# Will this change to a Trainium2 kernel pass its check?

The kernel runs 3 model parts in a row (ast, owsm, falcon3) on the 8 cores of one Trainium2 chip. It is written with Tile and Bass and kept as a source tree under src/, which a build step joins into one file. The check builds it, runs it in the instruction-level simulator with the race detector on, and compares the outputs with a reference. The source before the change passes.

## The change

~~~diff
--- a/src/ast/config.py
+++ b/src/ast/config.py
@@ -4,8 +4,7 @@
 EXCHANGES = 8
 G_A, B_A, B_O, G_M, B_M, B_DOWN, B_UP, B_Q, ROWS = 0, 12, 24, 36, 48, 60, 72, 78, 84
 ROW_LOADS = 13
-QKV, UP, O, DOWN, LOADS = 0, 3, 5, 9, 12
-FIRST_LOAD = 1
+QKV, UP, DOWN, O = ((1, 3), (13, 3)), ((4, 2), (16, 2)), ((6, 3), (26, 3)), ((9, 4), (29, 4))
 def bias_col(layer, part):
     return 6 * layer + part
 
--- a/src/ast/layer.py
+++ b/src/ast/layer.py
@@ -2,8 +2,6 @@
 from src.ast import enter
 from src.common import attention, exchange, fold, local, mlp, norm, project, residual, stream, warm
 from src.common.kit import AF, EXP_SET
-def wait_loads(k, engine, layer, first, count):
-    stream.landed(k, engine, cfg.FIRST_LOAD + cfg.LOADS * layer + first, count)
 def _qkv(k, layer):
     t = k.t
     at, g = cfg.bias_col(layer, 0), cfg.G_A + 6 * layer
@@ -16,14 +14,14 @@
     if i == 0:
         k.pe.wait_ge(k.s.pick, layer + 1)
     else:
-        wait_loads(k, k.pe, layer, cfg.UP, 2)
+        stream.landed(k, k.pe, *cfg.UP[layer])
     b = (cfg.B_A, cfg.B_M)[i] + 6 * layer
     fold.products(k, (_qkv, _up)[i](k, layer)[0], cfg.TILES, 3, k.t.vec0b[:, b:b + 6], bank)
 def fold_finish(k, layer, i, bank):
     w, gain, own, out = (_qkv, _up)[i](k, layer)
     fold.finish(k, w, cfg.TILES, 3, gain, own, out, bank, 2 * layer + i)
 def pick(k, layer, pid):
-    wait_loads(k, k.dve, layer, cfg.QKV, 3)
+    stream.landed(k, k.dve, *cfg.QKV[layer])
     enter.pick(k, layer, pid)
 def center(k, layer, c, half):
     at = 4 * layer + 2 * half + c + 1
@@ -69,7 +67,7 @@
 def between(k, layer, before, beside):
     s = k.s
     e = cfg.EXCHANGES * layer
-    wait_loads(k, k.pe, layer, cfg.O, 4)
+    stream.landed(k, k.pe, *cfg.O[layer])
     k.pe.wait_ge(s.mix, 5 * layer + 5)
     before()
     k.pe.wait_ge(s.arr[e + 2], 16)
@@ -96,7 +94,7 @@
     mlp.up(k, c, getattr(t, f"a{layer}_up"), (t.ag0, t.ag1)[c], cfg.TILES, cfg.HIDDEN, AF.Gelu_apprx_tanh, t.bias[:, at:at + 3],
            cfg.EXCHANGES * layer + 4 + c, 6 * layer + 3 * c)
     if c == 0:
-        wait_loads(k, k.pe, layer, cfg.DOWN, 3)
+        stream.landed(k, k.pe, *cfg.DOWN[layer])
         k.pe.wait_ge(s.norm[1], 14 * layer + 14)
         k.pe.wait_ge(s.fin, (7, 11)[layer])
         for engine in (k.act, k.dve):
--- a/src/ast/plan.py
+++ b/src/ast/plan.py
@@ -27,8 +27,9 @@
     out = [(t.stage[:, :, i, :], ins["ast_w_" + name][layer].rearrange("(f p) c -> p f c", p=128)) for i, name in enumerate("qkv")]
     up_rows, down_rows = (ins["ast_w_" + name][layer].rearrange("(f p) c -> p f c", p=128) for name in ("up", "down"))
     out += [(up[:, i:i + 3, :], up_rows[:, i:i + 3, :]) for i in (0, 3)]
+    out += [(down[:, i, :], down_rows[:, i, :]) for i in range(3)]
     for i in (0, 2):
         out.append((o[:, 2 * i:2 * i + 4:2, :], rows_o[0:128, i:i + 2, :]))
         out.append((o[0:64, 2 * i + 1:2 * i + 4:2, :], rows_o[128:192, i:i + 2, :]))
-    return out + [(down[:, i, :], down_rows[:, i, :]) for i in range(3)]
+    return out
 
--- a/src/owsm/config.py
+++ b/src/owsm/config.py
@@ -5,8 +5,7 @@
 TAPS, MERGE_TAPS, F3_G, ROWS2 = 0, 40, 88, 104
 ROW_LOADS = 12 + 2 + 3 + 2 + 1 + 1
 QKV_BIAS, IN_BIAS, MUP_BIAS = 12, 15, 17
-FIRST_LOAD = 25
-QKV, IN, POS, MUP, MDOWN, OUT, O, MERGE, LOADS = 0, 3, 5, 7, 9, 11, 19, 27, 43
+O, QKV, IN, POS, MUP, MDOWN, OUT, MERGE = (18, 8), (33, 3), (36, 2), (38, 2), (40, 2), (42, 2), (44, 8), (52, 16)
 NORM, BRANCH, MIX, NORM_M, SUMS = 17, 19, 21, 23, 25
 RES, XB = 8, 10
 ACC = BRES = 8
--- a/src/owsm/layer.py
+++ b/src/owsm/layer.py
@@ -1,10 +1,9 @@
-from src.common import attention, mlp, norm, outlet, project, residual, warm
+from src.common import attention, mlp, norm, outlet, project, residual, stream, warm
 from src.common.kit import AF, EXP_SET, OP, own
 from src.falcon3 import config as f3_cfg
 from src.falcon3 import enter as f3
 from src.owsm import att, branch, conv, merge, setup
 from src.owsm import config as cfg
-from src.owsm.setup import wait_loads
 def enter(k, c, bank, sums_exchange):
     t, s = k.t, k.s
     mlp.sums(k, c, 6, bank, sums_exchange)
@@ -42,23 +41,23 @@
         if step in (7, 8):
             conv.convolve(k, step - 7)
         if step in (9, 10):
-            wait_loads(k, k.pe, cfg.OUT, 8)
+            stream.landed(k, k.pe, *cfg.OUT)
             conv.output(k, step - 9)
         if step == 11:
             conv.merge_conv(k, 1, 0, 7, 0, ((s.loc, 2), (s.dg, 3)))
         if step == 12:
             conv.merge_conv(k, 1, 1, 7, 1, ((s.wa, 1),))
-    wait_loads(k, k.dve, cfg.POS, 2)
+    stream.landed(k, k.dve, *cfg.POS)
     bias = t.bias[:, cfg.QKV_BIAS + 2:cfg.QKV_BIAS + 3]
     attention.attention(k, bias, cfg.UNITS, cfg.QIN + 2, cfg.KIN + 4, cfg.VIN + 1,
                         lambda i: t.mixs[:, 513 - 128 * i:641 - 128 * i], {5: lambda: att.send(k)}, t.hank, beside)
 def merge_branches(k):
     t, s = k.t, k.s
-    wait_loads(k, k.pe, cfg.MERGE, 16)
+    stream.landed(k, k.pe, *cfg.MERGE)
     k.pe.wait_ge(s.mix, cfg.UNITS // 2 + 5)
     k.pe.wait_ge(s.wa, 2)
     merge.product(k, 1)
-    wait_loads(k, k.pe, cfg.O, 8)
+    stream.landed(k, k.pe, *cfg.O)
     for r in range(2):
         att.output(k, r)
     for r in range(2):
@@ -74,7 +73,7 @@
     t, s = k.t, k.s
     if c == 0:
         k.pe.wait_ge(s.fin, 14)
-        wait_loads(k, k.pe, cfg.MDOWN, 2)
+        stream.landed(k, k.pe, *cfg.MDOWN)
     mlp.up(k, c, t.o_mup, (t.og0, t.og1)[c], cfg.TILES, cfg.HIDDEN, AF.Silu, t.bias[:, cfg.MUP_BIAS:cfg.MUP_BIAS + 2], cfg.NORM_M + c, cfg.UP + 2 * c)
     if c == 0:
         k.pe.wait_ge(s.norm[1], cfg.NORM0 + 14)
--- a/src/owsm/plan.py
+++ b/src/owsm/plan.py
@@ -24,16 +24,18 @@
     mine = flags[bass.ds(pid, 1), :]
     out.append((t.edge[:], bass.AP(mine.tensor, mine.offset, [[0, 128], [1, 4]])))
     return out
+def _split(k, dst, name, order, step):
+    src = k.ins["owsm_" + name][:, :].rearrange("(f p) c -> p f c", p=128)
+    return [(dst[:, i:i + step, :], src[:, i:i + step, :]) for i in order]
+def early(k):
+    return _split(k, k.t.o_o, "w_o", range(8), 1)
 def loads(k):
     ins, t = k.ins, k.t
-    tiles = lambda name: ins["owsm_" + name][:, :].rearrange("(f p) c -> p f c", p=128)
-    out = [(t.o_qkv[:, :, i * 128:(i + 1) * 128], tiles("w_" + name)) for i, name in enumerate("qkv")]
-    split = lambda dst, name, order, step: [(dst[:, i:i + step, :], tiles(name)[:, i:i + step, :]) for i in order]
-    out += split(t.o_in, "w_in", (0, 4), 4)
+    out = [(t.o_qkv[:, :, i * 128:(i + 1) * 128], ins["owsm_w_" + name][:, :].rearrange("(f p) c -> p f c", p=128)) for i, name in enumerate("qkv")]
+    out += _split(k, t.o_in, "w_in", (0, 4), 4)
     for h in range(2):
         row = ins["owsm_pos_bias"][h:h + 1, :]
         out.append((t.hank[:, h, :], bass.AP(row.tensor, row.offset, [[1, 128], [1, 1152]])))
-    out += split(t.o_mup, "w_mup", (0, 4), 4) + split(t.o_mdown, "w_mdown", (0, 1), 1)
-    out += split(t.o_out, "w_out", range(8), 1) + split(t.o_o, "w_o", range(8), 1)
-    return out + split(t.o_merge, "w_merge", (*range(8, 16), *range(8)), 1)
+    out += _split(k, t.o_mup, "w_mup", (0, 4), 4) + _split(k, t.o_mdown, "w_mdown", (0, 1), 1)
+    return out + _split(k, t.o_out, "w_out", range(8), 1) + _split(k, t.o_merge, "w_merge", (*range(8, 16), *range(8)), 1)
 
--- a/src/owsm/setup.py
+++ b/src/owsm/setup.py
@@ -1,8 +1,6 @@
 from src.common import fold, stream, vectors
 from src.common.kit import OP
 from src.owsm import config as cfg
-def wait_loads(k, engine, first, count):
-    stream.landed(k, engine, cfg.FIRST_LOAD + first, count)
 def columns(k, bank, row_loads, v0):
     t, s = k.t, k.s
     k.pe.wait_ge(s.rows, 16 * row_loads)
@@ -20,17 +18,17 @@
 def _parts(k, which):
     t = k.t
     return {
-        4: (t.o_qkv, 3, cfg.G_A, cfg.B_A, cfg.B_Q, cfg.QKV_BIAS, cfg.QKV, 3),
-        5: (t.o_in, 2, cfg.G_G, cfg.B_G, cfg.B_IN, cfg.IN_BIAS, cfg.IN, 2),
-        6: (t.o_mup, 2, cfg.G_M, cfg.B_M, cfg.B_MUP, cfg.MUP_BIAS, cfg.MUP, 2),
+        4: (t.o_qkv, 3, cfg.G_A, cfg.B_A, cfg.B_Q, cfg.QKV_BIAS, cfg.QKV),
+        5: (t.o_in, 2, cfg.G_G, cfg.B_G, cfg.B_IN, cfg.IN_BIAS, cfg.IN),
+        6: (t.o_mup, 2, cfg.G_M, cfg.B_M, cfg.B_MUP, cfg.MUP_BIAS, cfg.MUP),
     }[which]
 def fold_products(k, which, bank):
-    w, parts, _, bias, _, _, first, count = _parts(k, which)
-    wait_loads(k, k.pe, first, count)
+    w, parts, _, bias, _, _, loads = _parts(k, which)
+    stream.landed(k, k.pe, *loads)
     fold.products(k, w, cfg.TILES, parts, k.t.vec1b[:, bias:bias + 8], bank)
 def fold_finish(k, which, bank):
     t = k.t
-    w, parts, gain, _, own, out, _, _ = _parts(k, which)
+    w, parts, gain, _, own, out, _ = _parts(k, which)
     fold.finish(k, w, cfg.TILES, parts, t.vec1[:, gain:gain + 8], t.vec1[:, own:own + parts], t.bias[:, out:out + parts], bank, which)
 def diagonals(k):
     t = k.t
--- a/src/schedule.py
+++ b/src/schedule.py
@@ -106,11 +106,11 @@
     mlp = ("hid", "psrc*")
     return (
         every(*small, *heads, *own, *mlp, "pdst*", "vec*", "edge", "bmask", "rows*", "an*", "ag*", "mixs0", "mixs1", "mixg0", "mixg1", "xrow", "stage",
-              "yrow", "a0_*", "a1_*", "on*", "og*", "mixs", "bsrc", "diag", "hank", "o_qkv", "o_in", "o_mup", "o_mdown", "o_out", "o_o"),
+              "yrow", "a0_*", "a1_*", "on*", "og*", "mixs", "bsrc", "diag", "hank", "o_qkv", "o_in", "o_mup", "o_mdown", "o_o"),
         every(*small, *heads, "edge", "bmask", "vec2", "yrow", "og*", "mixs", "mixg", "bsrc", "bdst", "cg", "gu", "gated", "pair", "gstat", "wpair",
-              "hank", "diag", "mdiag", "o_qkv", "o_in", "o_out", "o_merge", "f_gu0", "f_gu1") + [k.y0[:, :]],
+              "hank", "diag", "mdiag", "o_qkv", "o_in", "o_out", "o_merge", "f_gu0") + [k.y0[:, :]],
         every(*small, *own, *mlp, "vec1b", "edge", "bmask", "on*", "og*", "mixg", "pair", "wpair", "mdiag", "o_o", "o_merge", "o_mup", "o_mdown",
-              "f_gu2", "f_gu3", "f_part", "f_got", "f_tile", "f_y"),
+              "f_gu*", "f_part", "f_got", "f_tile", "f_y"),
         every("ident", "ones", "vec2", "eps", "ps", "x", "xb", "pdst*", "psrc*", "yrow", "f_y", "f_h", "f_sq", "f_log", "f_rms", "f_gate", "f_act", "f_up", "f_hid",
               "f_gu*", "f_down") + [k.y1[:, :]],
         every("ident", "ps", "f_hid", "f_down", "f_tile", "f_src", "f_dst", "f_fin", "f_row", "f_all"),
--- a/src/traffic.py
+++ b/src/traffic.py
@@ -5,30 +5,30 @@
 def ast(k, pid):
     sp, s = k.sp, k.s
     first, second, owsm = ast_plan.loads(k, 0), ast_plan.loads(k, 1), owsm_plan.loads(k)
-    nxt = stream.issue(k, ast_plan.x_load(k) + first[0:3], 0)
+    nxt = stream.issue(k, ast_plan.x_load(k) + first[0:5], 0)
     sp.wait_ge(s.arr[1], 16)
-    nxt = stream.issue(k, first[3:12], nxt)
+    nxt = stream.issue(k, first[5:12], nxt)
     sp.wait_ge(s.pick, 1)
-    nxt = stream.issue(k, second[0:9], nxt)
+    nxt = stream.issue(k, second[0:5] + owsm_plan.early(k), nxt)
     sp.wait_ge(s.arr[5], 16)
-    nxt = stream.issue(k, second[9:12] + owsm[0:5], nxt)
+    stream.issue_rows(k, sp, owsm_plan.rows(k, pid))
+    nxt = stream.issue(k, second[5:8], nxt)
     sp.wait_ge(s.arr[9], 16)
-    stream.issue_rows(k, sp, owsm_plan.rows(k, pid))
-    nxt = stream.issue(k, owsm[5:19], nxt)
-    sp.wait_ge(s.arr[13], 16)
-    return stream.issue(k, owsm[19:27], nxt)
+    return stream.issue(k, second[8:12] + owsm[0:11], nxt)
 def branches(k, nxt):
     sp, s = k.sp, k.s
     loads = owsm_plan.loads(k)
     sp.wait_ge(s.arr[18], 16)
-    nxt = stream.issue(k, loads[27:35], nxt)
+    nxt = stream.issue(k, loads[11:19], nxt)
     sp.wait_ge(s.arr[20], 16)
     sp.wait_ge(s.prj, 18)
-    nxt = stream.issue(k, loads[35:43] + f3_plan.gate_up(k, 0, 9), nxt)
+    nxt = stream.issue(k, loads[19:35] + f3_plan.gate_up(k, 0, 4), nxt)
     sp.wait_ge(s.arr[16], 16)
     return nxt
 def rest(k, nxt):
     sp, s = k.sp, k.s
+    sp.wait_ge(s.at, 2)
+    nxt = stream.issue(k, f3_plan.gate_up(k, 4, 9), nxt)
     sp.wait_ge(s.arr[24], 16)
     return stream.issue(k, f3_plan.gate_up(k, 9, 16), nxt)
 def gates(k, nxt):
~~~

## Review

The diff renumbers part of the weight loads, moves loads across the waits in src/traffic.py and changes the tile lists in src/schedule.py. Starting from the call stream.issue in the diff, where are the loads issued, counted and waited on, and do any users of FIRST_LOAD, wait_loads or landed remain outside the hunks?

~~~text
$ grep -rnE 'stream\.|def landed|def issue|FIRST_LOAD|wait_loads|cfg\.LOADS|s\.dma|s\.load|s\.stream|gate_up\(' src
src/traffic.py:8:    nxt = stream.issue(k, ast_plan.x_load(k) + first[0:3], 0)
src/traffic.py:10:    nxt = stream.issue(k, first[3:12], nxt)
src/traffic.py:12:    nxt = stream.issue(k, second[0:9], nxt)
src/traffic.py:14:    nxt = stream.issue(k, second[9:12] + owsm[0:5], nxt)
src/traffic.py:16:    stream.issue_rows(k, sp, owsm_plan.rows(k, pid))
src/traffic.py:17:    nxt = stream.issue(k, owsm[5:19], nxt)
src/traffic.py:19:    return stream.issue(k, owsm[19:27], nxt)
src/traffic.py:24:    nxt = stream.issue(k, loads[27:35], nxt)
src/traffic.py:27:    nxt = stream.issue(k, loads[35:43] + f3_plan.gate_up(k, 0, 9), nxt)
src/traffic.py:33:    return stream.issue(k, f3_plan.gate_up(k, 9, 16), nxt)
src/traffic.py:36:    stream.issue(k, f3_plan.down(k), nxt)
src/schedule.py:20:    k.s = sems.alloc(tc, stream.RING, ARRIVALS)
src/schedule.py:57:    stream.issue_rows(k, k.act, ast_plan.rows(k, pid))
src/common/stream.py:2:def issue(k, loads, first):
src/common/stream.py:8:def issue_rows(k, engine, loads):
src/common/stream.py:11:def landed(k, engine, first, count):
src/owsm/config.py:8:FIRST_LOAD = 25
src/owsm/layer.py:7:from src.owsm.setup import wait_loads
src/owsm/layer.py:45:            wait_loads(k, k.pe, cfg.OUT, 8)
src/owsm/layer.py:51:    wait_loads(k, k.dve, cfg.POS, 2)
src/owsm/layer.py:57:    wait_loads(k, k.pe, cfg.MERGE, 16)
src/owsm/layer.py:61:    wait_loads(k, k.pe, cfg.O, 8)
src/owsm/layer.py:77:        wait_loads(k, k.pe, cfg.MDOWN, 2)
src/owsm/setup.py:4:def wait_loads(k, engine, first, count):
src/owsm/setup.py:5:    stream.landed(k, engine, cfg.FIRST_LOAD + first, count)
src/owsm/setup.py:29:    wait_loads(k, k.pe, first, count)
src/ast/config.py:8:FIRST_LOAD = 1
src/ast/layer.py:5:def wait_loads(k, engine, layer, first, count):
src/ast/layer.py:6:    stream.landed(k, engine, cfg.FIRST_LOAD + cfg.LOADS * layer + first, count)
src/ast/layer.py:19:        wait_loads(k, k.pe, layer, cfg.UP, 2)
src/ast/layer.py:26:    wait_loads(k, k.dve, layer, cfg.QKV, 3)
src/ast/layer.py:72:    wait_loads(k, k.pe, layer, cfg.O, 4)
src/ast/layer.py:99:        wait_loads(k, k.pe, layer, cfg.DOWN, 3)
src/falcon3/gates.py:12:        stream.landed(k, k.pe, cfg.FIRST_LOAD, cfg.DOWN)
src/falcon3/down.py:10:        stream.landed(k, k.pe, cfg.FIRST_LOAD + cfg.DOWN, cfg.LOADS - cfg.DOWN)
src/falcon3/config.py:4:FIRST_LOAD = 68
src/falcon3/plan.py:9:def gate_up(k, lo, hi):
~~~

The list shows three routines in src/common/stream.py, with stream.RING in src/schedule.py line 20 and FIRST_LOAD = 68 in src/falcon3/config.py; the wait_loads users printed are the ones the diff replaces. From those lines: how do issue and landed map a load number to a semaphore and a count, and does issue itself wait when a ring semaphore is reused?

~~~text
$ cat -n src/common/stream.py | sed -n '1,40p'
1	RING = 12
2	def issue(k, loads, first):
3	    for i, (dst, src) in enumerate(loads, first):
4	        if i >= RING:
5	            k.sp.wait_ge(k.s.ring[i % RING], 16 * (i // RING))
6	        k.sp.dma_start(out=dst, in_=src).then_inc(k.s.ring[i % RING], 16)
7	    return first + len(loads)
8	def issue_rows(k, engine, loads):
9	    for dst, src in loads:
10	        engine.dma_start(out=dst, in_=src).then_inc(k.s.rows, 16)
11	def landed(k, engine, first, count):
12	    for i in range(first + max(0, count - RING), first + count):
13	        engine.wait_ge(k.s.ring[i % RING], 16 * (i // RING + 1))
~~~

The list shows src/schedule.py as the place where the semaphores are set up, and the diff edits its tile lists near line 106. From that hunk: how do the every lists bound the life of o_o, o_out and f_gu tiles?

~~~text
$ cat -n src/schedule.py | sed -n '40,119p'
40	    setup.masks(k)
41	    setup.fold_finish(k, 4, 7)
42	    setup.fold_finish(k, 5, 5)
43	    setup.diagonals(k)
44	def end_section(k, i):
45	    for engine in (k.pe, k.act, k.dve, k.pool):
46	        engine.drain().then_inc(k.s.end[i], 1)
47	def first_weights(k, pid):
48	    ast_layer.pick(k, 0, pid)
49	    k.pe.wait_ge(k.s.rows, 16 * ast_cfg.ROW_LOADS)
50	    vectors.to_columns(k, k.t.rows0, ast_cfg.ROWS, 3, k.t.vec0, k.t.vec0b, 0)
51	    for engine in (k.pe, k.dve, k.pool):
52	        engine.wait_ge(k.s.vec, 3)
53	    ast_layer.fold_products(k, 0, 0, 3)
54	    ast_layer.fold_finish(k, 0, 0, 3)
55	def start(k, pid, pid_dve):
56	    s = k.s
57	    stream.issue_rows(k, k.act, ast_plan.rows(k, pid))
58	    k.act.preload_act_table_set(EXP_SET)
59	    consts.write(k)
60	    ast_enter.clear(k)
61	    ast_enter.enter(k)
62	    for engine in (k.pe, k.act, k.dve, k.pool):
63	        engine.wait_ge(s.const, 4)
64	    ast_layer.layer(k, 0, lambda: first_weights(k, pid_dve), lambda: more_weights(k, pid_dve), lambda: second_products(k), lambda: second_weights(k))
65	    ast_layer.layer(k, 1, lambda: None, lambda: columns_of_owsm(k), lambda: products_of_owsm(k), lambda: prepare_owsm(k))
66	    owsm_layer.begin(k)
67	def gates(k):
68	    s = k.s
69	    k.pe.wait_ge(s.da, owsm_cfg.DOWN // 2 + 8)
70	    k.pe.wait_ge(s.dd, owsm_cfg.DOWN // 2 + 8)
71	    warm.warm(k, 0, 8)
72	    f3_enter.gain(k)
73	    owsm_layer.send_sums(k)
74	    f3_gates.product(k, 0)
75	    f3_enter.factor(k)
76	    k.act.preload_act_table(AF.Silu)
77	    f3_gates.product(k, 1)
78	    f3_gates.hidden(k, 0)
79	    f3_gates.product(k, 2)
80	    f3_gates.hidden(k, 1)
81	    owsm_layer.close_chunk(k, 0)
82	    f3_gates.product(k, 3)
83	    f3_gates.hidden(k, 2)
84	    owsm_layer.close_chunk(k, 1)
85	    owsm_layer.output(k)
86	    f3_gates.hidden(k, 3)
87	def finish(k):
88	    s = k.s
89	    for half in range(2):
90	        f3_down.partial(k, half)
91	    for half in range(2):
92	        f3_down.finish(k, half)
93	    for i in range(8):
94	        k.pool.wait_ge(s.sent[i], (64, 80, 64, 48, 64, 64, 48, 64)[i])
95	    k.pool.wait_ge(s.out, 32)
96	def store(k, out, rows):
97	    k.tc.no_sync_barrier()
98	    for i in range(0, out.shape[0], 80):
99	        k.sp.dma_start(out=out[i:i + 80], in_=rows[i:i + 80], max_dma_last_dim=2048)
100	    k.tc.no_sync_barrier()
101	def sections(k):
102	    every = lambda *names: arena.touched(k.t, *names)
103	    small = ("ident", "ones", "bias", "eps", "ps", "vec1")
104	    heads = ("sb", "nmax", "rsum", "rinv", "mixq", "q", "k", "v", "vt", "p", "pt")
105	    own = ("x", "c", "sq", "xb", "lnv", "rstd")
106	    mlp = ("hid", "psrc*")
107	    return (
108	        every(*small, *heads, *own, *mlp, "pdst*", "vec*", "edge", "bmask", "rows*", "an*", "ag*", "mixs0", "mixs1", "mixg0", "mixg1", "xrow", "stage",
109	              "yrow", "a0_*", "a1_*", "on*", "og*", "mixs", "bsrc", "diag", "hank", "o_qkv", "o_in", "o_mup", "o_mdown", "o_out", "o_o"),
110	        every(*small, *heads, "edge", "bmask", "vec2", "yrow", "og*", "mixs", "mixg", "bsrc", "bdst", "cg", "gu", "gated", "pair", "gstat", "wpair",
111	              "hank", "diag", "mdiag", "o_qkv", "o_in", "o_out", "o_merge", "f_gu0", "f_gu1") + [k.y0[:, :]],
112	        every(*small, *own, *mlp, "vec1b", "edge", "bmask", "on*", "og*", "mixg", "pair", "wpair", "mdiag", "o_o", "o_merge", "o_mup", "o_mdown",
113	              "f_gu2", "f_gu3", "f_part", "f_got", "f_tile", "f_y"),
114	        every("ident", "ones", "vec2", "eps", "ps", "x", "xb", "pdst*", "psrc*", "yrow", "f_y", "f_h", "f_sq", "f_log", "f_rms", "f_gate", "f_act", "f_up", "f_hid",
115	              "f_gu*", "f_down") + [k.y1[:, :]],
116	        every("ident", "ps", "f_hid", "f_down", "f_tile", "f_src", "f_dst", "f_fin", "f_row", "f_all"),
117	    )
118	def run(tc, ins, outs):
119	    k = kernel_state(tc, ins, outs)
~~~

src/common/stream.py lines 4 to 6 show that issue waits for the previous load of the same ring slot, and lines 11 to 13 show landed waiting per load number; schedule.py lines 107 to 117 show the lists but not the placement. From arena.touched there: at which offsets do o_o, o_out, o_merge, hank, f_gu, the weight tiles and rows lie?

~~~text
$ grep -rnE 'arena|"(o_|f_gu|a0_|a1_|a\{|hank|rows|stage|mix|yrow|og|on|ag|an)|o_o\b|o_out|f_gu|o_merge' src
src/schedule.py:7:from src.common import arena, consts, sems, stream, vectors, warm
src/schedule.py:19:    k.t = arena.place(nc)
src/schedule.py:102:    every = lambda *names: arena.touched(k.t, *names)
src/schedule.py:103:    small = ("ident", "ones", "bias", "eps", "ps", "vec1")
src/schedule.py:104:    heads = ("sb", "nmax", "rsum", "rinv", "mixq", "q", "k", "v", "vt", "p", "pt")
src/schedule.py:108:        every(*small, *heads, *own, *mlp, "pdst*", "vec*", "edge", "bmask", "rows*", "an*", "ag*", "mixs0", "mixs1", "mixg0", "mixg1", "xrow", "stage",
src/schedule.py:109:              "yrow", "a0_*", "a1_*", "on*", "og*", "mixs", "bsrc", "diag", "hank", "o_qkv", "o_in", "o_mup", "o_mdown", "o_out", "o_o"),
src/schedule.py:110:        every(*small, *heads, "edge", "bmask", "vec2", "yrow", "og*", "mixs", "mixg", "bsrc", "bdst", "cg", "gu", "gated", "pair", "gstat", "wpair",
src/schedule.py:111:              "hank", "diag", "mdiag", "o_qkv", "o_in", "o_out", "o_merge", "f_gu0", "f_gu1") + [k.y0[:, :]],
src/schedule.py:112:        every(*small, *own, *mlp, "vec1b", "edge", "bmask", "on*", "og*", "mixg", "pair", "wpair", "mdiag", "o_o", "o_merge", "o_mup", "o_mdown",
src/schedule.py:113:              "f_gu2", "f_gu3", "f_part", "f_got", "f_tile", "f_y"),
src/schedule.py:114:        every("ident", "ones", "vec2", "eps", "ps", "x", "xb", "pdst*", "psrc*", "yrow", "f_y", "f_h", "f_sq", "f_log", "f_rms", "f_gate", "f_act", "f_up", "f_hid",
src/schedule.py:115:              "f_gu*", "f_down") + [k.y1[:, :]],
src/common/arena.py:6:    "ones": (256, [128], BF16),
src/common/arena.py:15:    "rows0": (2304, [128], BF16),
src/common/arena.py:16:    "rows1": (2560, [128], BF16),
src/common/arena.py:17:    "rows2": (2816, [128], BF16),
src/common/arena.py:23:    "mixq": (3872, [2, 128], BF16),
src/common/arena.py:29:    "an0": (OWN_AT + 7680, [6, 48], BF16),
src/common/arena.py:30:    "an1": (OWN_AT + 8256, [6, 32], BF16),
src/common/arena.py:31:    "ag0": (GATHER, [8, 6, 48], BF16),
src/common/arena.py:32:    "ag1": (GATHER + 6144, [8, 6, 32], BF16),
src/common/arena.py:37:    "mixs0": (WORK + 11520, [384], BF16),
src/common/arena.py:38:    "mixs1": (WORK + 12288, [256], BF16),
src/common/arena.py:39:    "mixg0": (WORK + 12864, [8, 48], BF16),
src/common/arena.py:40:    "mixg1": (WORK + 13632, [8, 32], BF16),
src/common/arena.py:41:    "mixs": (WORK + 11520, [642], BF16),
src/common/arena.py:42:    "mixg": (WORK + 12864, [8, 82], BF16),
src/common/arena.py:51:    "stage": (BRANCH + 5120, [6, 3, 192], BF16),
src/common/arena.py:52:    "yrow": (BRANCH + 10464, [1024], BF16),
src/common/arena.py:53:    "on0": (OWN_AT + 7680, [8, 48], BF16),
src/common/arena.py:54:    "on1": (OWN_AT + 8448, [8, 32], BF16),
src/common/arena.py:55:    "og0": (GATHER, [8, 8, 48], BF16),
src/common/arena.py:56:    "og1": (GATHER + 6144, [8, 8, 32], BF16),
src/common/arena.py:65:    "hank": (BRANCH + 12512, [2, 1152], BF16),
src/common/arena.py:69:    "o_qkv": (W_OWSM, [8, 384], BF16),
src/common/arena.py:70:    "o_in": (W_OWSM + 6144, [8, 256], BF16),
src/common/arena.py:71:    "o_o": (W_OWSM + 10240, [8, 1024], BF16),
src/common/arena.py:72:    "o_out": (W_OWSM + 26624, [8, 1024], BF16),
src/common/arena.py:73:    "o_merge": (W_OWSM + 43008, [16, 1024], BF16),
(78 lines in all)
~~~

The grep in src/common/arena.py showed the offset terms for o_o, o_out, o_merge, hank, stage and rows, but not the values of W_OWSM, BRANCH, GATHER, nor the falcon3 tiles. The hazards are shared bytes under o_o (issued earlier), o_out and f_gu (issued later), the rows, a queue of waits in sp, and the ring counts. From that file: which tiles overlap which bytes?

~~~text
$ cat -n src/common/arena.py | sed -n '1,80p'
1	from types import SimpleNamespace
2	from src.common.kit import BF16, F32
3	SMALL, OWN_AT, GATHER, WORK, INBOX, BRANCH, W_AST, W_OWSM, SIZE = 0, 4608, 13568, 23808, 38016, 48256, 76128, 128352, 212608
4	PLACES = {
5	    "ident": (0, [128], BF16),
6	    "ones": (256, [128], BF16),
7	    "vec0": (512, [84], F32),
8	    "vec0b": (864, [84], BF16),
9	    "vec1": (1056, [104], F32),
10	    "vec1b": (1472, [104], BF16),
11	    "vec2": (1696, [104], F32),
12	    "bias": (2112, [32], F32),
13	    "edge": (2240, [4], F32),
14	    "eps": (2272, [2], F32),
15	    "rows0": (2304, [128], BF16),
16	    "rows1": (2560, [128], BF16),
17	    "rows2": (2816, [128], BF16),
18	    "nmax": (3072, [4], F32),
19	    "rsum": (3104, [4], F32),
20	    "rinv": (3136, [4], F32),
21	    "lnv": (3168, [88], F32),
22	    "rstd": (3520, [88], F32),
23	    "mixq": (3872, [2, 128], BF16),
24	    "bmask": (4384, [4, 8], F32),
25	    "x": (OWN_AT, [8, 80], F32),
26	    "c": (OWN_AT + 2560, [8, 80], F32),
27	    "sq": (OWN_AT + 5120, [8, 80], BF16),
28	    "xb": (OWN_AT + 6400, [8, 80], BF16),
29	    "an0": (OWN_AT + 7680, [6, 48], BF16),
30	    "an1": (OWN_AT + 8256, [6, 32], BF16),
31	    "ag0": (GATHER, [8, 6, 48], BF16),
32	    "ag1": (GATHER + 6144, [8, 6, 32], BF16),
33	    "q": (WORK, [640], BF16),
34	    "v": (WORK + 2560, [5, 128], BF16),
35	    "p": (WORK + 3840, [3, 640], BF16),
36	    "pt": (WORK + 7680, [3, 640], BF16),
37	    "mixs0": (WORK + 11520, [384], BF16),
38	    "mixs1": (WORK + 12288, [256], BF16),
39	    "mixg0": (WORK + 12864, [8, 48], BF16),
40	    "mixg1": (WORK + 13632, [8, 32], BF16),
41	    "mixs": (WORK + 11520, [642], BF16),
42	    "mixg": (WORK + 12864, [8, 82], BF16),
43	    "hid": (WORK, [3, 640], BF16),
44	    "psrc0": (WORK + 3840, [8, 384], BF16),
45	    "psrc1": (WORK + 9984, [8, 256], BF16),
46	    "k": (BRANCH + 20480, [640], BF16),
47	    "vt": (INBOX, [640], BF16),
48	    "pdst0": (INBOX, [8, 384], BF16),
49	    "pdst1": (INBOX + 6144, [8, 256], BF16),
50	    "xrow": (BRANCH, [768], BF16),
51	    "stage": (BRANCH + 5120, [6, 3, 192], BF16),
52	    "yrow": (BRANCH + 10464, [1024], BF16),
53	    "on0": (OWN_AT + 7680, [8, 48], BF16),
54	    "on1": (OWN_AT + 8448, [8, 32], BF16),
55	    "og0": (GATHER, [8, 8, 48], BF16),
56	    "og1": (GATHER + 6144, [8, 8, 32], BF16),
57	    "cg": (INBOX + 1280, [8, 86], F32),
58	    "gu": (INBOX + 4032, [8, 86], BF16),
59	    "gated": (INBOX + 5408, [8, 82], BF16),
60	    "pair": (INBOX + 6720, [16, 82], BF16),
61	    "gstat": (INBOX + 9344, [2, 86], F32),
62	    "sb": (BRANCH, [2, 640], F32),
63	    "bsrc": (BRANCH + 5120, [2, 646], BF16),
64	    "bdst": (BRANCH + 7712, [8, 2, 86], BF16),
65	    "hank": (BRANCH + 12512, [2, 1152], BF16),
66	    "wpair": (BRANCH + 25312, [16, 80], BF16),
67	    "diag": (W_AST, [40, 128], BF16),
68	    "mdiag": (W_AST + 10240, [48, 128], BF16),
69	    "o_qkv": (W_OWSM, [8, 384], BF16),
70	    "o_in": (W_OWSM + 6144, [8, 256], BF16),
71	    "o_o": (W_OWSM + 10240, [8, 1024], BF16),
72	    "o_out": (W_OWSM + 26624, [8, 1024], BF16),
73	    "o_merge": (W_OWSM + 43008, [16, 1024], BF16),
74	    "o_mup": (W_OWSM + 75776, [8, 256], BF16),
75	    "o_mdown": (W_OWSM + 79872, [2, 1024], BF16),
76	    "f_part": (BRANCH, [8, 96], BF16),
77	    "f_got": (BRANCH + 1536, [8, 96], BF16),
78	    "f_tile": (BRANCH + 3072, [96], BF16),
79	    "f_y": (GATHER, [8, 96], BF16),
80	    "f_h": (GATHER + 1536, [16, 96], BF16),
~~~

Lines 3 and 69 to 75 give W_OWSM = 128352, so o_o starts at 128352 + 10240 = 138592 and o_out at 128352 + 26624 = 154976, clear of W_AST for the names printed. The a0_, a1_ and f_gu tiles come after line 80 of src/common/arena.py. Which bytes do they take, and who shares bytes with o_o and o_out?

~~~text
$ cat -n src/common/arena.py | sed -n '81,140p'
81	    "f_sq": (GATHER + 4608, [8, 96], BF16),
82	    "f_log": (GATHER + 6144, [96], F32),
83	    "f_rms": (GATHER + 6528, [96], F32),
84	    "f_gate": (BRANCH + 3264, [2, 192], F32),
85	    "f_act": (BRANCH + 4800, [2, 192], F32),
86	    "f_up": (BRANCH + 6336, [2, 192], F32),
87	    "f_hid": (BRANCH + 7872, [8, 96], BF16),
88	    "f_src": (BRANCH + 12512, [16, 96], BF16),
89	    "f_dst": (BRANCH + 15584, [2, 8, 96], BF16),
90	    "f_fin": (BRANCH + 18656, [2, 96], BF16),
91	    "f_row": (BRANCH + 23040, [2, 128], BF16),
92	    "f_all": (BRANCH + 23552, [8, 2, 128], BF16),
93	    "f_gu0": (W_AST + 22528, [7, 2048], BF16),
94	    "f_gu1": (W_OWSM, [2, 2048], BF16),
95	    "f_gu2": (W_OWSM + 26624, [3, 2048], BF16),
96	    "f_gu3": (W_OWSM + 10240, [4, 2048], BF16),
97	    "f_down": (W_OWSM + 43008, [8, 2048], BF16),
98	    "a0_qkv": (W_AST, [6, 384], BF16),
99	    "a0_o": (W_AST + 4608, [8, 768], BF16),
100	    "a0_up": (W_AST + 16896, [6, 384], BF16),
101	    "a0_down": (W_AST + 21504, [3, 768], BF16),
102	    "a1_qkv": (W_AST + 26112, [6, 384], BF16),
103	    "a1_o": (W_AST + 30720, [8, 768], BF16),
104	    "a1_up": (W_AST + 43008, [6, 384], BF16),
105	    "a1_down": (W_AST + 47616, [3, 768], BF16),
106	}
107	def place(nc):
108	    nc.alloc_sbuf_tensor("slab", [128, SIZE // 2], BF16)
109	    start = nc.sbuf_base - SIZE
110	    t = SimpleNamespace()
111	    for name, (offset, shape, dtype) in PLACES.items():
112	        setattr(t, name, nc.alloc_sbuf_tensor_at(name, [128, *shape], dtype, offset=start + offset))
113	    t.ps = nc.alloc_psum_tensor("banks", [128, 8, 512], F32)
114	    return t
115	def half_words(t, bank):
116	    return t.ps[:, bank, :].bitcast(BF16)
117	def touched(t, *names):
118	    hit = lambda name: any(name == x or x.endswith("*") and name.startswith(x[:-1]) for x in names)
119	    return [x[:] for name, x in vars(t).items() if hit(name)]
~~~

Lines 69 to 105 of src/common/arena.py show o_o (offset 10240, 16384 bytes) shared with f_gu3, o_out with f_gu2, o_qkv with f_gu1, and f_gu0 over a1 tiles. The diff moves layer 1 O and the first five owsm loads (QKV and IN) behind arr[9]. In src/ast/layer.py, what stands on the PE around the wait for O?

~~~text
$ cat -n src/ast/layer.py | sed -n '26,105p'
26	    wait_loads(k, k.dve, layer, cfg.QKV, 3)
27	    enter.pick(k, layer, pid)
28	def center(k, layer, c, half):
29	    at = 4 * layer + 2 * half + c + 1
30	    norm.center(k, c, cfg.TILES, (4, 5)[c] if half == 0 else (6, 1)[c], 14 * layer + 7 * half, at, at)
31	def scale(k, layer, c, half):
32	    t = k.t
33	    e = cfg.EXCHANGES * layer + 4 * half + c
34	    norm.scale(k, c, cfg.TILES, (4, 5)[c] if half == 0 else (6, 1)[c], 14 * layer + 7 * half, t.eps[:, 0:1],
35	               (t.an0, t.an1)[c], (t.ag0, t.ag1)[c], e, e - 4 if e >= 4 else None)
36	def carry(k, layer, half):
37	    at = (cfg.B_O, cfg.B_DOWN)[half] + 6 * layer
38	    for c in range(2):
39	        norm.carry(k, c, cfg.TILES, 14 * layer + 7 * half, k.t.vec0[:, at:at + 6])
40	def project_chunk(k, layer, c):
41	    t, s = k.t, k.s
42	    at = cfg.bias_col(layer, 0)
43	    if c == 0:
44	        k.pe.wait_ge(s.fin, 4 * layer + 2)
45	        warm.warm(k, 6, (9, 13)[layer])
46	    elif layer == 0:
47	        k.pe.wait_ge(s.fin, 1)
48	    project.project(k, c, getattr(t, f"a{layer}_qkv"), (t.ag0, t.ag1)[c], cfg.TILES, ((6, 7, 0), (1, 2, 3))[c], t.bias[:, at:at + 3],
49	                    cfg.EXCHANGES * layer + c, 6 * layer, 4 * layer)
50	def attend(k, layer):
51	    t, s = k.t, k.s
52	    e = cfg.EXCHANGES * layer
53	    at = cfg.bias_col(layer, 2)
54	    project.turn_v(k, 4, 4 * layer, layer)
55	    mixes = (t.mixs0, t.mixs1)
56	    def send(c):
57	        mix = mixes[c][:].rearrange("p (s t) -> p s t", s=8)
58	        exchange.scatter(k, e + 2 + c, (t.mixg0, t.mixg1)[c][:], mix, "R p S t -> S p R t")
59	    for i in (2, 3, 6, 7):
60	        k.act.wait_ge(s.sent[i], 16 * layer)
61	    attention.attention(k, t.bias[:, at:at + 1], 10 * layer, 2 * layer + 2, 4 * layer + 4, layer + 1,
62	                        lambda i: mixes[i // 3][:, i % 3 * 128:i % 3 * 128 + 128], {3: lambda: send(0), 5: lambda: send(1)})
63	def mix_out(k, layer, c, tiles):
64	    t, s = k.t, k.s
65	    got, width = (t.mixg0, t.mixg1)[c], (48, 32)[c]
66	    mm = local.product(k, getattr(t, f"a{layer}_o"), got, 8, tiles, width, (7, 0)[c])
67	    if cfg.TILES - 1 in tiles:
68	        mm.then_inc(s.acc, 1)
69	def between(k, layer, before, beside):
70	    s = k.s
71	    e = cfg.EXCHANGES * layer
72	    wait_loads(k, k.pe, layer, cfg.O, 4)
73	    k.pe.wait_ge(s.mix, 5 * layer + 5)
74	    before()
75	    k.pe.wait_ge(s.arr[e + 2], 16)
76	    mix_out(k, layer, 0, range(0, 6))
77	    residual.add(k, 0, cfg.TILES, 7, 4 * layer + 1, 4 * layer + 1)
78	    center(k, layer, 0, 1)
79	    k.pe.wait_ge(s.arr[e + 3], 16)
80	    mix_out(k, layer, 1, range(0, 3))
81	    scale(k, layer, 0, 1)
82	    mix_out(k, layer, 1, range(3, 6))
83	    residual.add(k, 1, cfg.TILES, 0, 4 * layer + 2, 4 * layer + 2)
84	    center(k, layer, 1, 1)
85	    k.pe.wait_ge(s.res, 4 * layer + 3)
86	    beside()
87	    scale(k, layer, 1, 1)
88	    carry(k, layer, 1)
89	    k.act.preload_act_table(AF.Gelu_apprx_tanh)
90	def feed_chunk(k, layer, c):
91	    t, s = k.t, k.s
92	    at = cfg.bias_col(layer, 3)
93	    if c == 0:
94	        k.pe.wait_ge(s.fin, 4 * layer + 4)
95	        warm.warm(k, 2, 8)
96	    mlp.up(k, c, getattr(t, f"a{layer}_up"), (t.ag0, t.ag1)[c], cfg.TILES, cfg.HIDDEN, AF.Gelu_apprx_tanh, t.bias[:, at:at + 3],
97	           cfg.EXCHANGES * layer + 4 + c, 6 * layer + 3 * c)
98	    if c == 0:
99	        wait_loads(k, k.pe, layer, cfg.DOWN, 3)
100	        k.pe.wait_ge(s.norm[1], 14 * layer + 14)
101	        k.pe.wait_ge(s.fin, (7, 11)[layer])
102	        for engine in (k.act, k.dve):
103	            engine.wait_ge(s.sent[2], 16 * layer + 16)
104	            engine.wait_ge(s.sent[3], 16 * layer + 16)
105	    else:
~~~

Line 72 shows the PE wait for O standing before its waits on s.mix (line 73) and arr[e + 2] (line 75), and line 33 numbers the exchange of scale with 4 * half. Those lines do not show the projection order in layer. From the new wait sp.wait_ge(s.at, 2) in the diff, and s.pick, s.rows, s.prj and s.arr there: who increments each and who waits?

~~~text
$ grep -rnE 's\.at\b|s\.pick|s\.rows|s\.prj|s\.arr\[|"at"|ARRIVALS|traffic\.|merge\.product' src
src/traffic.py:9:    sp.wait_ge(s.arr[1], 16)
src/traffic.py:11:    sp.wait_ge(s.pick, 1)
src/traffic.py:13:    sp.wait_ge(s.arr[5], 16)
src/traffic.py:15:    sp.wait_ge(s.arr[9], 16)
src/traffic.py:18:    sp.wait_ge(s.arr[13], 16)
src/traffic.py:23:    sp.wait_ge(s.arr[18], 16)
src/traffic.py:25:    sp.wait_ge(s.arr[20], 16)
src/traffic.py:26:    sp.wait_ge(s.prj, 18)
src/traffic.py:28:    sp.wait_ge(s.arr[16], 16)
src/traffic.py:32:    sp.wait_ge(s.arr[24], 16)
src/traffic.py:35:    k.sp.wait_ge(k.s.arr[29], 16)
src/traffic.py:37:    k.sp.wait_ge(k.s.arr[27], 16)
src/schedule.py:15:ARRIVALS = 34
src/schedule.py:20:    k.s = sems.alloc(tc, stream.RING, ARRIVALS)
src/schedule.py:49:    k.pe.wait_ge(k.s.rows, 16 * ast_cfg.ROW_LOADS)
src/schedule.py:124:        nxt = traffic.ast(k, pid_sp)
src/schedule.py:128:        nxt = traffic.branches(k, nxt)
src/schedule.py:133:        nxt = traffic.rest(k, nxt)
src/schedule.py:137:        traffic.gates(k, nxt)
src/schedule.py:144:            k.sp.wait_ge(s.arr[e], 16)
src/common/stream.py:10:        engine.dma_start(out=dst, in_=src).then_inc(k.s.rows, 16)
src/common/mlp.py:7:    k.pe.wait_ge(s.arr[e], 16)
src/common/mlp.py:47:    k.pe.wait_ge(s.arr[e], 16)
src/common/project.py:5:    k.pe.wait_ge(s.arr[e], 16)
src/common/project.py:10:        mm.then_inc(s.prj, 1)
src/common/project.py:11:    k.dve.wait_ge(s.prj, j0 + 3 * c + 1)
src/common/project.py:17:    k.act.wait_ge(s.prj, j0 + 3 * c + 2)
src/common/project.py:19:    k.act.wait_ge(s.prj, j0 + 3 * c + 3)
src/common/exchange.py:2:    k.pool.remote_dma_broadcast_einops(dst, src, k.s.arr[e], done or k.s.sent[e % 8], repeat=pattern)
src/common/exchange.py:4:    k.pool.remote_dma_broadcast_einops(dst, src, k.s.arr[e], k.s.sent[e % 8], rearrange=pattern)
src/common/sems.py:43:    "at",
src/owsm/att.py:10:    k.pe.wait_ge(s.arr[cfg.MIX], 16)
src/owsm/att.py:11:    local.product(k, t.o_o, t.mixg, 8, range(4 * r, 4 * r + 4), WIDE, BANKS[r], 4 * r).then_inc(s.at, 1)
src/owsm/att.py:14:    k.dve.wait_ge(s.at, r + 1)
src/owsm/layer.py:60:    merge.product(k, 1)
src/owsm/layer.py:67:    merge.product(k, 0)
src/owsm/layer.py:108:    k.pool.wait_ge(s.arr[cfg.BRANCH + 1], 16)
src/owsm/layer.py:132:    k.pool.wait_ge(k.s.arr[f3_cfg.INPUT], 16)
src/owsm/setup.py:8:    k.pe.wait_ge(s.rows, 16 * row_loads)
src/owsm/branch.py:9:    k.pe.wait_ge(s.arr[cfg.NORM + c], 16)
(49 lines in all)
~~~

src/owsm/att.py lines 10 to 14 show s.at incremented by the PE after the o_o product and awaited by the DVE; src/common/project.py line 10 increments s.prj. That grep's printed lines do not name the writer of s.pick. Its lines 124 to 144 of src/schedule.py place the traffic routines. In what sections do they stand, what orders sp against s.end, and what does line 144 wait for?

~~~text
$ cat -n src/schedule.py | sed -n '118,165p'
118	def run(tc, ins, outs):
119	    k = kernel_state(tc, ins, outs)
120	    t, s = k.t, k.s
121	    pid, pid_dve, pid_sp = k.act.partition_id(), k.dve.partition_id(), k.sp.partition_id()
122	    done = sections(k)
123	    with tc.tile_critical(name="ast", done={(s.end[0], 4): done[0]}):
124	        nxt = traffic.ast(k, pid_sp)
125	        start(k, pid, pid_dve)
126	        end_section(k, 0)
127	    with tc.tile_critical(name="branches", done={(s.end[1], 4): done[1]}):
128	        nxt = traffic.branches(k, nxt)
129	        owsm_layer.branches(k)
130	        end_section(k, 1)
131	    store(k, outs[0][:, :], k.y0[:, :])
132	    with tc.tile_critical(name="rest", done={(s.end[2], 4): done[2]}):
133	        nxt = traffic.rest(k, nxt)
134	        owsm_layer.rest(k)
135	        end_section(k, 2)
136	    with tc.tile_critical(name="gates", done={(s.end[3], 4): done[3]}):
137	        traffic.gates(k, nxt)
138	        gates(k)
139	        end_section(k, 3)
140	    store(k, outs[1][:, :], k.y1[:, :])
141	    with tc.tile_critical(name="down", done={(s.end[4], 4): done[4]}):
142	        finish(k)
143	        for e in (32, 33):
144	            k.sp.wait_ge(s.arr[e], 16)
145	        end_section(k, 4)
146	    tc.no_sync_barrier()
147	    for half in range(2):
148	        out = outs[2][:, half * 1024:(half + 1) * 1024].rearrange("p (r c) -> p r c", r=8)
149	        k.sp.dma_start(out=out, in_=t.f_all[0:96, :, half, :])
~~~

Lines 123 to 144 of src/schedule.py show that each section has done lists, that the y0 store stands between branches and rest, and line 144 waits for arr[32] and arr[33]; no sp wait on s.end is printed. From f_gu, rows and project_chunk printed earlier: in which order does layer call its steps, how does gate_up map onto f_gu tiles, and who uses rows1, rows2 and edge?

~~~text
$ grep -rnE '\b(before|beside|after|feed_chunk|attend|between|carry|project_chunk)\(|[^_]scale\(k|def layer|def gate_up|f_gu|t\.rows|t\.edge|s\.pick|"pick|k\.s\.pick|\.pick\(|exchange\.(gather|spread|broadcast)' src
src/traffic.py:11:    sp.wait_ge(s.pick, 1)
src/schedule.py:27:    ast_layer.pick(k, 1, pid)
src/schedule.py:48:    ast_layer.pick(k, 0, pid)
src/schedule.py:50:    vectors.to_columns(k, k.t.rows0, ast_cfg.ROWS, 3, k.t.vec0, k.t.vec0b, 0)
src/schedule.py:111:              "hank", "diag", "mdiag", "o_qkv", "o_in", "o_out", "o_merge", "f_gu0", "f_gu1") + [k.y0[:, :]],
src/schedule.py:113:              "f_gu2", "f_gu3", "f_part", "f_got", "f_tile", "f_y"),
src/schedule.py:115:              "f_gu*", "f_down") + [k.y1[:, :]],
src/common/norm.py:18:def carry(k, c, tiles, n0, bias, src=None):
src/common/norm.py:22:def scale(k, c, tiles, bank, n0, eps, n, g, e, before):
src/common/norm.py:41:    exchange.gather(k, e, g[:].rearrange("p r f t -> p r (f t)"), n[:].rearrange("p f t -> p (f t)"), "R p c -> S p R c")
src/common/arena.py:93:    "f_gu0": (W_AST + 22528, [7, 2048], BF16),
src/common/arena.py:94:    "f_gu1": (W_OWSM, [2, 2048], BF16),
src/common/arena.py:95:    "f_gu2": (W_OWSM + 26624, [3, 2048], BF16),
src/common/arena.py:96:    "f_gu3": (W_OWSM + 10240, [4, 2048], BF16),
src/common/outlet.py:16:    exchange.gather(k, e, dram[:, :], k.t.yrow[0:OWN, 0:tiles * 128], "R p f -> S (R p) f", k.s.out)
src/common/sems.py:6:    "pick",
src/owsm/att.py:17:        op = k.dve.scalar_tensor_tensor(out[:, :, col], ps[:, :, col], t.edge[:, i:i + 1], t.bmask[:, i, 4 * r:4 * r + 4], OP.mult, OP.add)
src/owsm/layer.py:21:    norm.scale(k, c, cfg.TILES, (4, 5)[c], cfg.NORM0, t.eps[:, 0:1], (t.on0, t.on1)[c], (t.og0, t.og1)[c], cfg.NORM + c, 12 + c)
src/owsm/layer.py:33:def attend(k):
src/owsm/layer.py:37:    def beside(step):
src/owsm/layer.py:41:            branch.scale(k)
src/owsm/layer.py:72:    norm.scale(k, c, cfg.TILES, (6, 7)[c], cfg.NORM0 + 7, t.eps[:, 0:1], (t.on0, t.on1)[c], (t.og0, t.og1)[c], cfg.NORM_M + c, cfg.NORM + c)
src/owsm/layer.py:73:def feed_chunk(k, c):
src/owsm/layer.py:97:        norm.carry(k, c, cfg.TILES, cfg.NORM0, k.t.vec1[:, cfg.B_MERGE:cfg.B_MERGE + 8], k.t.xb)
src/owsm/layer.py:98:    outlet.rows(k, 6, 6, cfg.XB, 1, 0)
src/owsm/layer.py:110:    attend(k)
src/owsm/layer.py:118:        norm.carry(k, c, cfg.TILES, cfg.NORM0 + 7, t.vec1[:, cfg.B_MDOWN:cfg.B_MDOWN + 8])
src/owsm/layer.py:123:    feed_chunk(k, 0)
src/owsm/layer.py:125:    feed_chunk(k, 1)
src/owsm/layer.py:136:    outlet.rows(k, cfg.TILES, 7, cfg.XB + 4, 2, 1)
src/owsm/setup.py:9:    v1 = vectors.to_columns(k, t.rows1, cfg.ROWS1, bank, t.vec1, t.vec1b, v0)
src/owsm/setup.py:11:    v2 = vectors.to_columns(k, t.rows2, cfg.ROWS2, bank, t.vec2, None, v1)
src/owsm/setup.py:18:        op = k.dve.tensor_scalar(t.bmask[:, i, :], t.vec1[:, at:at + 8], t.edge[:, i % 2:i % 2 + 1], None, OP.mult)
src/owsm/plan.py:15:        out.append((t.rows1[8 * i:8 * i + 8, :], column("owsm_" + name)))
src/owsm/plan.py:17:        out.append((t.rows1[at:at + 2, :], column("owsm_" + name)))
src/owsm/plan.py:19:        out.append((t.rows1[cfg.B_Q + i:cfg.B_Q + i + 1, :], column("owsm_" + name)))
src/owsm/plan.py:20:    out.append((t.rows2[0:40, :], ins["owsm_taps"][:, :].rearrange("j (f p) -> (j f) p", p=128)))
src/owsm/plan.py:21:    out.append((t.rows2[40:88, :], ins["owsm_merge_taps"][:, :].rearrange("j (f p) -> (j f) p", p=128)))
src/owsm/plan.py:22:    out.append((t.rows2[88:104, :], column("falcon3_g_m")))
src/owsm/plan.py:25:    out.append((t.edge[:], bass.AP(mine.tensor, mine.offset, [[0, 128], [1, 4]])))
(73 lines in all)
~~~

That grep named norm.py line 41 as the gather of scale, setup.py lines 9 and 11 as the readers of rows1 and rows2, and edge in att.py and setup.py; its printed lines do not show the order in layer or gate_up's mapping, both still open. From the call layer(k, 1, ...) in schedule.py: where in src/ast/layer.py do the four callbacks stand against scale and between?

~~~text
$ cat -n src/ast/layer.py | sed -n '105,150p'
105	    else:
106	        k.act.preload_act_table_set(EXP_SET)
107	    mlp.down(k, c, getattr(t, f"a{layer}_down"), cfg.TILES, cfg.HIDDEN, 6 * layer + 3 * c + 3, 12 * layer)
108	    mlp.send(k, c, cfg.TILES, 12 * layer, cfg.EXCHANGES * layer + 6 + c)
109	def close_chunk(k, layer, c):
110	    mlp.sums(k, c, cfg.TILES, (2, 3)[c], cfg.EXCHANGES * layer + 6 + c)
111	    residual.add(k, c, cfg.TILES, (2, 3)[c], 4 * layer + 3 + c, 4 * layer + 3 + c)
112	def layer(k, n, late, before, beside, ahead):
113	    k.pe.wait_ge(k.s.da, 6 * n)
114	    k.pe.wait_ge(k.s.dd, 6 * n)
115	    for c in range(2):
116	        if n:
117	            close_chunk(k, n - 1, c)
118	        center(k, n, c, 0)
119	        scale(k, n, c, 0)
120	    late()
121	    carry(k, n, 0)
122	    for c in range(2):
123	        project_chunk(k, n, c)
124	    attend(k, n)
125	    between(k, n, before, beside)
126	    ahead()
127	    for c in range(2):
128	        feed_chunk(k, n, c)
~~~

Lines 115 to 126 answer: scale (n, c, 0) sends before late, project_chunk and between, so callbacks given to between and ahead follow exchange 9 in layer 1. The load constants other than FIRST_LOAD and LOADS keep their names in the diff and become pairs, one per layer in ast; does any use outside the hunks still treat one as a number, and which callbacks in schedule.py call columns and fold_products?

~~~text
$ grep -rnE '\bcfg\.(QKV|UP|DOWN|O|IN|POS|MUP|MDOWN|OUT|MERGE)\b|_cfg\.(QKV|UP|O|IN|POS|MUP|MDOWN|OUT|MERGE)\b|^(NORM|UP|RES|PRJ|DOWN|ACC|.*\bUP\b).* = |def (columns_of_owsm|products_of_owsm|prepare_owsm|more_weights|second_products|second_weights)|(fold_products|columns)\(k' src
src/schedule.py:24:def more_weights(k, pid):
src/schedule.py:25:    ast_layer.fold_products(k, 0, 1, 3)
src/schedule.py:28:def second_products(k):
src/schedule.py:29:    ast_layer.fold_products(k, 1, 0, 7)
src/schedule.py:30:    ast_layer.fold_products(k, 1, 1, 5)
src/schedule.py:31:def second_weights(k):
src/schedule.py:34:def columns_of_owsm(k):
src/schedule.py:35:    setup.columns(k, 4, ast_cfg.ROW_LOADS + owsm_cfg.ROW_LOADS, 3)
src/schedule.py:36:def products_of_owsm(k):
src/schedule.py:37:    setup.fold_products(k, 4, 7)
src/schedule.py:38:    setup.fold_products(k, 5, 5)
src/schedule.py:39:def prepare_owsm(k):
src/schedule.py:50:    vectors.to_columns(k, k.t.rows0, ast_cfg.ROWS, 3, k.t.vec0, k.t.vec0b, 0)
src/schedule.py:53:    ast_layer.fold_products(k, 0, 0, 3)
src/common/mlp.py:3:UP = (2, 3, 4)
src/common/vectors.py:3:def to_columns(k, rows, count, bank, out, out_b, v0):
src/owsm/config.py:10:NORM, BRANCH, MIX, NORM_M, SUMS = 17, 19, 21, 23, 25
src/owsm/config.py:11:RES, XB = 8, 10
src/owsm/config.py:12:ACC = BRES = 8
src/owsm/config.py:13:NORM0 = 28
src/owsm/config.py:15:PRJ, QIN, KIN, VIN = 12, 4, 8, 2
src/owsm/config.py:17:UP, DOWN = 12, 24
src/owsm/layer.py:45:            wait_loads(k, k.pe, cfg.OUT, 8)
src/owsm/layer.py:51:    wait_loads(k, k.dve, cfg.POS, 2)
src/owsm/layer.py:57:    wait_loads(k, k.pe, cfg.MERGE, 16)
src/owsm/layer.py:61:    wait_loads(k, k.pe, cfg.O, 8)
src/owsm/layer.py:77:        wait_loads(k, k.pe, cfg.MDOWN, 2)
src/owsm/layer.py:78:    mlp.up(k, c, t.o_mup, (t.og0, t.og1)[c], cfg.TILES, cfg.HIDDEN, AF.Silu, t.bias[:, cfg.MUP_BIAS:cfg.MUP_BIAS + 2], cfg.NORM_M + c, cfg.UP + 2 * c)
src/owsm/layer.py:83:    mlp.down(k, c, t.o_mdown, cfg.TILES, cfg.HIDDEN, cfg.UP + 2 * c + 2, cfg.DOWN)
src/owsm/layer.py:84:    k.dve.wait_ge(s.da, cfg.DOWN // 2 + 4 * c + 4)
src/owsm/layer.py:85:    k.dve.wait_ge(s.dd, cfg.DOWN // 2 + 4 * c + 4)
src/owsm/layer.py:114:    setup.fold_products(k, 6, 3)
src/owsm/layer.py:134:        mlp.send(k, c, cfg.TILES, cfg.DOWN, cfg.SUMS + c)
src/owsm/setup.py:6:def columns(k, bank, row_loads, v0):
src/owsm/setup.py:9:    v1 = vectors.to_columns(k, t.rows1, cfg.ROWS1, bank, t.vec1, t.vec1b, v0)
src/owsm/setup.py:11:    v2 = vectors.to_columns(k, t.rows2, cfg.ROWS2, bank, t.vec2, None, v1)
src/owsm/setup.py:23:        4: (t.o_qkv, 3, cfg.G_A, cfg.B_A, cfg.B_Q, cfg.QKV_BIAS, cfg.QKV, 3),
src/owsm/setup.py:24:        5: (t.o_in, 2, cfg.G_G, cfg.B_G, cfg.B_IN, cfg.IN_BIAS, cfg.IN, 2),
src/owsm/setup.py:25:        6: (t.o_mup, 2, cfg.G_M, cfg.B_M, cfg.B_MUP, cfg.MUP_BIAS, cfg.MUP, 2),
src/owsm/setup.py:27:def fold_products(k, which, bank):
(50 lines in all)
~~~

The visible uses of the load constants are replaced by the diff, while cfg.UP and cfg.DOWN in src/owsm/layer.py are the numbers of src/owsm/config.py line 17 and stay. The output stopped at 40 of 50 lines, so the rest are unseen. In src/schedule.py columns is called at line 35 and fold_products at lines 25, 29, 30, 37, 38 and 53. Open: the gate_up mapping and the body of norm.scale. Does the changed kernel pass the check?

## Verdict

1. The change reorders loads on sp, replaces offsets by load numbers, and issues o_o and the rows earlier and o_out and part of gate_up later. 2. Counts: 1 + 12 + 5 + 8 + 3 + 4 + 11 + 8 + 16 = 68, which is FIRST_LOAD in src/falcon3/config.py line 4. The new pairs match this order, and stream.py lines 4 to 6 wait before reusing a ring slot. 3. Bytes: o_o has offset 10240 and 16384 bytes under W_OWSM; in arena.py f_gu3 alone shares it, and that load stays behind arr[24]. The loads of gate_up(k, 4, 9) keep arr[20] and prj ahead of them on sp and now also stand behind arr[16] and s.at. 4. Blocking: layer 1 O and the loads of owsm_plan.loads now follow arr[9]. layer.py lines 115 to 125 send exchange 9 in scale before between, where O, columns and products wait. second_products needs layer 1 UP, issued behind pick before arr[5]. s.at comes from att.py line 11 after the MERGE and O waits, whose loads stand earlier on sp. 5. Rows: the wait in schedule.py line 49 is in late, ahead of between, which sends exchange 5; arr[5] likely orders the new increments after it. 6. Open: norm.scale's body, gate_up's mapping and ten hidden lines of the last list. The heaviest risk, a wait cycle at arr[9], does not close into a cycle on these lines; the kernel likely passes.

Forecast: passes.

## The check

~~~text
tile_stack_ast_owsm_falcon3.py: 36 modules, 1502 lines
Relative error of output 0 in the simulator: 4.131e-03
Relative error of output 1 in the simulator: 5.190e-03
Relative error of output 2 in the simulator: 6.160e-03
1 passed
~~~

## What the pass rests on

The check passed on the changed kernel, with relative errors of 4.131e-03, 5.190e-03 and 6.160e-03. From layer.py lines 86 and 87, where beside stands before the scale that sends exchange 5, and the issue of second[0:5] in the diff: what are the exact lines of src/traffic.py now, around the waits on s.pick and s.arr[5]?

~~~text
$ cat -n src/traffic.py | sed -n '1,40p'
1	from src.ast import plan as ast_plan
2	from src.common import stream
3	from src.falcon3 import plan as f3_plan
4	from src.owsm import plan as owsm_plan
5	def ast(k, pid):
6	    sp, s = k.sp, k.s
7	    first, second, owsm = ast_plan.loads(k, 0), ast_plan.loads(k, 1), owsm_plan.loads(k)
8	    nxt = stream.issue(k, ast_plan.x_load(k) + first[0:5], 0)
9	    sp.wait_ge(s.arr[1], 16)
10	    nxt = stream.issue(k, first[5:12], nxt)
11	    sp.wait_ge(s.pick, 1)
12	    nxt = stream.issue(k, second[0:5] + owsm_plan.early(k), nxt)
13	    sp.wait_ge(s.arr[5], 16)
14	    stream.issue_rows(k, sp, owsm_plan.rows(k, pid))
15	    nxt = stream.issue(k, second[5:8], nxt)
16	    sp.wait_ge(s.arr[9], 16)
17	    return stream.issue(k, second[8:12] + owsm[0:11], nxt)
18	def branches(k, nxt):
19	    sp, s = k.sp, k.s
20	    loads = owsm_plan.loads(k)
21	    sp.wait_ge(s.arr[18], 16)
22	    nxt = stream.issue(k, loads[11:19], nxt)
23	    sp.wait_ge(s.arr[20], 16)
24	    sp.wait_ge(s.prj, 18)
25	    nxt = stream.issue(k, loads[19:35] + f3_plan.gate_up(k, 0, 4), nxt)
26	    sp.wait_ge(s.arr[16], 16)
27	    return nxt
28	def rest(k, nxt):
29	    sp, s = k.sp, k.s
30	    sp.wait_ge(s.at, 2)
31	    nxt = stream.issue(k, f3_plan.gate_up(k, 4, 9), nxt)
32	    sp.wait_ge(s.arr[24], 16)
33	    return stream.issue(k, f3_plan.gate_up(k, 9, 16), nxt)
34	def gates(k, nxt):
35	    k.sp.wait_ge(k.s.arr[29], 16)
36	    stream.issue(k, f3_plan.down(k), nxt)
37	    k.sp.wait_ge(k.s.arr[27], 16)
~~~

Line 12 issues second[0:5] and the early loads behind the waits on s.arr[1] and s.pick, ahead of the wait on s.arr[5] at line 13. layer.py line 26 puts the wait for layer 1 QKV on the DVE, called from more_weights. From scale in layer.py line 34: does norm.scale, left open in the forecast, put DVE work ahead of its gather?

~~~text
$ cat -n src/common/norm.py | sed -n '1,41p'
1	from src.common import exchange
2	from src.common.kit import AF, OP, WIDTH, bcast, own
3	STEPS = 7
4	def center(k, c, tiles, bank, n0, x0, r0, src=None):
5	    t, s = k.t, k.s
6	    w = WIDTH[c]
7	    total = t.ps[:, bank, 0:w]
8	    x, d, sq, xb = (own(a[:, 0:tiles, :], c) for a in (src or t.x, t.c, t.sq, t.xb))
9	    k.pe.wait_ge(s.xb, x0)
10	    for f in range(tiles):
11	        mm = k.pe.matmul(total, t.ones[:], xb[:, f, :], start=f == 0, stop=f == tiles - 1)
12	    mm.then_inc(s.norm[c], 1)
13	    k.dve.wait_ge(s.res, r0)
14	    k.dve.wait_ge(s.norm[c], n0 + 1)
15	    k.dve.scalar_tensor_tensor(d, bcast(total, 1, tiles), -1.0 / (tiles * 128), x, OP.mult, OP.add).then_inc(s.norm[c], 1)
16	    k.act.wait_ge(s.norm[c], n0 + 2)
17	    k.act.activation(sq, d, AF.Square).then_inc(s.norm[c], 1)
18	def carry(k, c, tiles, n0, bias, src=None):
19	    x, old = (own(a[:, 0:tiles, :], c) for a in (k.t.x, src or k.t.x))
20	    k.pool.wait_ge(k.s.norm[c], n0 + 2)
21	    k.pool.tensor_tensor(x, old, bcast(bias, 2, WIDTH[c]), OP.add).then_inc(k.s.bres, 1)
22	def scale(k, c, tiles, bank, n0, eps, n, g, e, before):
23	    t, s = k.t, k.s
24	    w = WIDTH[c]
25	    total = t.ps[:, bank, 64:64 + w]
26	    d, sq = (own(a[:, 0:tiles, :], c) for a in (t.c, t.sq))
27	    log, rstd = t.lnv[:, c * 48:c * 48 + w], t.rstd[:, c * 48:c * 48 + w]
28	    k.pe.wait_ge(s.norm[c], n0 + 3)
29	    for f in range(tiles):
30	        mm = k.pe.matmul(total, t.ones[:], sq[:, f, :], start=f == 0, stop=f == tiles - 1)
31	    mm.then_inc(s.norm[c], 1)
32	    k.act.wait_ge(s.norm[c], n0 + 4)
33	    k.act.activation(log, total, AF.Ln, bias=eps, scale=1.0 / (tiles * 128)).then_inc(s.norm[c], 1)
34	    k.act.wait_ge(s.norm[c], n0 + 5)
35	    k.act.activation(rstd, log, AF.Exp, scale=-0.5).then_inc(s.norm[c], 1)
36	    k.dve.wait_ge(s.norm[c], n0 + 6)
37	    if before is not None:
38	        k.dve.wait_ge(s.sent[before % 8], 16 * (before // 8 + 1))
39	    k.dve.tensor_tensor(n[:], d, bcast(rstd, 1, tiles), OP.mult).then_inc(s.norm[c], 1)
40	    k.pool.wait_ge(s.norm[c], n0 + STEPS)
41	    exchange.gather(k, e, g[:].rearrange("p r f t -> p r (f t)"), n[:].rearrange("p f t -> p (f t)"), "R p c -> S p R c")
~~~

Lines 28 to 41 answer: scale has PE matmuls, a DVE product and then the gather. PE work for exchange 5 therefore follows second_products in beside. From line 12 of src/traffic.py, with the load numbers kept, does moving the two layer 1 UP loads behind the wait on s.arr[5] close a cycle of waits?

The safety rests on the issue order in src/traffic.py: the layer 1 UP loads, numbers 16 and 17, are issued ahead of the wait on s.arr[5]. The PE waits for them in second_products, called as beside at layer.py line 86, and the matmuls of scale at norm.py lines 28 to 31 stand behind that on the PE before exchange 5 is sent. With the UP loads behind s.arr[5], sp waits for exchange 5 and the PE waits for sp, so the run should deadlock with every load number unchanged.

~~~diff
--- a/src/traffic.py
+++ b/src/traffic.py
@@ -9,8 +9,9 @@
     sp.wait_ge(s.arr[1], 16)
     nxt = stream.issue(k, first[5:12], nxt)
     sp.wait_ge(s.pick, 1)
-    nxt = stream.issue(k, second[0:5] + owsm_plan.early(k), nxt)
+    nxt = stream.issue(k, second[0:3], nxt)
     sp.wait_ge(s.arr[5], 16)
+    nxt = stream.issue(k, second[3:5] + owsm_plan.early(k), nxt)
     stream.issue_rows(k, sp, owsm_plan.rows(k, pid))
     nxt = stream.issue(k, second[5:8], nxt)
     sp.wait_ge(s.arr[9], 16)
~~~

Deadlock of the run: sp likely waits on the arr semaphore of exchange 5 and the PE on ring slot 4 at value 32 (load 16, 16 modulo 12 is 4), with no data race reported.

~~~text
tile_stack_ast_owsm_falcon3.py: 36 modules, 1503 lines
E   concourse.bass_interp.DeadlockException: Deadlock detected!
Core 6 deadlocked waiting for Sem196 (arrive5), sem=0 is_ge 16 in I-226
Core 6 deadlocked waiting for Sem165 (norm1), sem=10 is_ge 14 in I-1065
Core 6 deadlocked waiting for Sem183 (ring4), sem=16 is_ge 32 in I-1031
Core 6 deadlocked waiting for Sem165 (norm1), sem=10 is_ge 13 in I-1062
Core 6 deadlocked waiting for Sem165 (norm1), sem=10 is_ge 11 in I-1058
(cores stuck: [0, 1, 2, 3, 4, 5, 6, 7]; every core's waits and its program are in check.log)
1 failed
~~~

## Why

In src/traffic.py, sp issues the layer 1 UP loads, numbers 16 and 17, ahead of its wait on s.arr[5]. The PE waits for them in second_products, called as beside in src/ast/layer.py before the PE matmuls of the scale for exchange 5. With the two UP loads moved behind the s.arr[5] wait and their numbers kept, the run deadlocked: core 6 listed arrive5 at 0 of 16, ring4 at 16 of 32 and norm1 at 10, below 11, 13 and 14. The source before the change also issued these loads ahead of that wait. The patch also moved the early o_o loads, and the runs isolate neither their position nor the safety of the other moved loads. The kernel passed with the layer 1 UP loads issued before the sp wait on s.arr[5], and deadlocked with them issued after it.

Read before the verdict: src/common/stream.py:1-40, src/schedule.py:40-119, src/common/arena.py:1-80, src/common/arena.py:81-140, src/ast/layer.py:26-105, src/schedule.py:118-165, src/ast/layer.py:105-150.
